# Will this change to a Trainium2 kernel pass its check?

The kernel runs 3 model parts in a row (siglip, confl, internlm) on the 8 cores of one Trainium2 chip. It is written with Tile and Bass and kept as a source tree under src/, which a build step joins into one file. The check builds it, runs it in the instruction-level simulator with the race detector on, and compares the outputs with a reference. The source before the change passes.

## The change

~~~diff
--- a/src/common/norm.py
+++ b/src/common/norm.py
@@ -1,11 +1,11 @@
 from concourse import mybir
-from src.common.order import aps, banks, sems, table
+from src.common.order import aps, banks, busy, sems, table
 OP, AF = mybir.AluOpType, mybir.ActivationFunctionType
 def over(row, K, W):
     return row.unsqueeze(1).to_broadcast([128, K, W])
 def spread(cols, W):
     return cols.unsqueeze(2).to_broadcast([128, cols.shape[1], W])
-def ln_columns(e, name, x, xm, K, W, gain, bias, eps, outs, t, bank, used, after):
+def ln_columns(e, x, xm, K, W, gain, bias, eps, outs, t, bank, used, after, spare=None):
     nc, c, A = e.nc, e.c, e.A
     pe, dv, ac = sems(e, "pe", "dv", "ac")
     D, cut = K * 128, K // 2
@@ -24,10 +24,14 @@
         (ac, 3 + on_act[0]): aps(*used["out"][0]), (ac, na - 1): aps(t.cen, t.cb, c.rs, *used["out"][1], *used["cols"]),
         (ac, na): aps(c.scrap),
     }
+    if spare is not None:
+        done[(pe, 3)] = banks(e, spare)
     with e.tc.tile_critical(done=done):
         for k in range(K):
             op = nc.tensor.matmul(mean, lhsT=c.ones_b[:], rhs=xm[:, k, :], start=k == 0, stop=k == K - 1)
         op.then_inc(pe, 1)
+        if spare is not None:
+            busy(e, spare, 4)
         nc.vector.wait_ge(pe, 1)
         for i, (a, b) in enumerate(half):
             nc.vector.scalar_tensor_tensor(cen[:, a:b, :], over(mean, b - a, W), -1.0 / D, x[:, a:b, :], op0=OP.mult, op1=OP.add).then_inc(dv, 1)
@@ -37,6 +41,8 @@
             for k in range(a, b):
                 op = nc.tensor.matmul(var, lhsT=c.ones_b[:], rhs=sq[:, k, :], start=k == 0, stop=k == K - 1)
         op.then_inc(pe, 1)
+        if spare is not None:
+            busy(e, spare, 8).then_inc(pe, 1)
         nc.scalar.wait_ge(pe, 2)
         nc.scalar.activation(rs, var, AF.Sqrt, bias=c.eps[:, eps : eps + 1], scale=1.0 / D).then_inc(ac, 1)
         nc.vector.wait_ge(ac, 3)
--- a/src/common/order.py
+++ b/src/common/order.py
@@ -12,12 +12,15 @@
     return [e.sem[n] for n in names]
 def table(e, func):
     return e.nc.scalar.activation(e.c.scrap[:, 1:2], e.c.scrap[:, 0:1], func)
+def busy(e, bank, n):
+    ones = e.c.ones_b
+    for _ in range(n):
+        op = e.nc.tensor.matmul(e.A.f32(bank, 512), lhsT=ones[:], rhs=ones[:, 0:1].to_broadcast([128, 512]), start=True, stop=True)
+    return op
 def keep_warm(e, bank, n):
-    pe, ones = e.sem["pe"], e.c.ones_b
-    with e.tc.tile_critical(done={(pe, 1): [ones[:], *banks(e, bank)]}):
-        for _ in range(n):
-            op = e.nc.tensor.matmul(e.A.f32(bank, 512), lhsT=ones[:], rhs=ones[:, 0:1].to_broadcast([128, 512]), start=True, stop=True)
-        op.then_inc(pe, 1)
+    pe = e.sem["pe"]
+    with e.tc.tile_critical(done={(pe, 1): [e.c.ones_b[:], *banks(e, bank)]}):
+        busy(e, bank, n).then_inc(pe, 1)
 def aps(*tensors):
     return [t[:] for t in tensors]
 def banks(e, *numbers):
--- a/src/common/proj.py
+++ b/src/common/proj.py
@@ -1,7 +1,7 @@
 from concourse import mybir
 from src.common.order import aps, banks, sems, table
 OP, AF = mybir.AluOpType, mybir.ActivationFunctionType
-def project(e, name, K, W, w, xb, out, copy, bank, used, recv=None, bias=None, src=None):
+def project(e, K, W, w, xb, out, copy, bank, used, recv=None, bias=None, src=None):
     nc, c, A = e.nc, e.c, e.A
     pe, dv, ac = sems(e, "pe", "dv", "ac")
     cut = K // 2
@@ -41,7 +41,7 @@
         for k in range(n):
             nc.tensor.transpose(ps[:, k, :], src[:, (k0 + k) * 128 : (k0 + k + 1) * 128], c.ident_b[0:W, 0:W])
         nc.vector.tensor_tensor(out[:, k0 : k0 + n, :], ps, bias[:, k0 : k0 + n].unsqueeze(2).to_broadcast([128, n, W]), OP.add)
-def back(e, name, src, K, W, out, bank, used):
+def back(e, src, K, W, out, bank, used):
     nc, c, A = e.nc, e.c, e.A
     pe, ac = sems(e, "pe", "ac")
     groups = [(k, min(8, K - k)) for k in range(0, K, 8)]
--- a/src/confl/conv.py
+++ b/src/confl/conv.py
@@ -10,10 +10,10 @@
 def gate(e):
     nc, s, A = e.nc, e.cf, e.A
     used = {"x": [s.xa, s.xaw], "out": [[s.hw0], [s.hw1]], "cols": [s.cols]}
-    norm.ln_columns(e, "cf_c_ln", s.xa, s.xaw, K, WW, vec(s, "g_c"), vec(s, "b_c"), 1, [s.hw0, s.hw1], Wide(s), [4, 5], used, AF.Sigmoid)
+    norm.ln_columns(e, s.xa, s.xaw, K, WW, vec(s, "g_c"), vec(s, "b_c"), 1, [s.hw0, s.hw1], Wide(s), [4, 5], used, AF.Sigmoid, spare=6)
     pe, dv, ac = sems(e, "pe", "dv", "ac")
     done = {
-        (pe, 4): aps(s.pw1, s.hw0, s.hw1, s.rows2, e.c.ident_b) + banks(e, 0, 1, 2, 3), (ac, 2): aps(s.sig) + banks(e, 0, 2),
+        (pe, 4): aps(s.pw1a, s.pw1b, s.hw0, s.hw1, s.rows2, e.c.ident_b) + banks(e, 0, 1, 2, 3), (ac, 2): aps(s.sig) + banks(e, 0, 2),
         (dv, 4): aps(s.sig, s.u, e.c.edge) + banks(e, 1, 3),
     }
     with e.tc.tile_critical(done=done):
@@ -24,7 +24,7 @@
                     m = 8 * i + 4 * g + j
                     for k in range(K):
                         h = (s.hw0, s.hw1)[k // 4][:, k % 4, :]
-                        nc.tensor.matmul(ps[:, j, :], lhsT=s.pw1[:, k, m * 128 : (m + 1) * 128], rhs=h, start=k == 0, stop=False)
+                        nc.tensor.matmul(ps[:, j, :], lhsT=(s.pw1a, s.pw1b)[k // 4][:, k % 4, m * 128 : (m + 1) * 128], rhs=h, start=k == 0, stop=False)
                     pick = e.c.ident_b[0:16, m : m + 1].to_broadcast([16, WW])
                     op = nc.tensor.matmul(ps[:, j, :], lhsT=s.rows2[0:16, :], rhs=pick, start=False, stop=True)
                 op.then_inc(pe, 1)
@@ -58,9 +58,9 @@
     nc, s = e.nc, e.cf
     nc.gpsimd.tensor_tensor(s.xb[:], s.xa[:, :, PAD : PAD + W], norm.spread(vec(s, "b_pw2"), W), OP.add)
     used = {"x": [s.cv, s.xm], "out": [[s.hn0], [s.hn1]], "cols": [s.cols]}
-    norm.ln_columns(e, "cf_dw_ln", s.cv, s.xm, K, W, vec(s, "g_dw"), vec(s, "b_dw"), 1, [s.hn0, s.hn1], s, [4, 5], used, AF.Silu)
+    norm.ln_columns(e, s.cv, s.xm, K, W, vec(s, "g_dw"), vec(s, "b_dw"), 1, [s.hn0, s.hn1], s, [4, 5], used, AF.Silu, spare=6)
     for i, hn in enumerate((s.hn0, s.hn1)):
         nc.scalar.activation(s.us[:, 4 * i : 4 * i + 4, :], hn[:], AF.Silu)
     used = {"src": [s.us], "x": [s.xb], "cols": [], "out": [s.xf], "copy": [s.xm]}
-    proj.project(e, "cf_pw2", K, W, s.pw2, s.xb, s.xf, s.xm, [2, 3], used, src=s.us)
+    proj.project(e, K, W, s.pw2, s.xb, s.xf, s.xm, [2, 3], used, src=s.us)
 
--- a/src/confl/load.py
+++ b/src/confl/load.py
@@ -49,9 +49,11 @@
     e.stream.load(s.wqkv, [(s.wqkv[:, :, j * 128 : (j + 1) * 128], blocks(i["confl_w_" + n])) for j, n in enumerate("qkv")])
 def weights_out(e):
     e.stream.whole((e.cf.wo, blocks(e.ins["confl_w_o"])))
-def weights_conv(e):
-    s, i = e.cf, e.ins
-    e.stream.whole((s.pw1, blocks(i["confl_w_pw1"])), (s.pw2, blocks(i["confl_w_pw2"])))
+def weights_pw1(e, half):
+    w = (e.cf.pw1a, e.cf.pw1b)[half]
+    e.stream.whole((w, blocks(e.ins["confl_w_pw1"])[:, 4 * half : 4 * half + 4, :]))
+def weights_pw2(e):
+    e.stream.whole((e.cf.pw2, blocks(e.ins["confl_w_pw2"])))
 def weights_ffn2(e):
     s, i = e.cf, e.ins
     e.stream.whole((s.f2up, blocks(i["confl_w_f2up"])), (s.f2down, blocks(i["confl_w_f2down"])))
--- a/src/confl/out.py
+++ b/src/confl/out.py
@@ -4,11 +4,12 @@
 from src.confl.ffn import vec
 AF = mybir.ActivationFunctionType
 def output(e):
-    nc, s = e.nc, e.cf
+    s = e.cf
     used = {"x": [s.xf, s.xm], "out": [[s.yT], [s.yT]], "cols": [s.cols]}
     outs = [s.yT[:, 0:4, :], s.yT[:, 4:8, :]]
-    norm.ln_columns(e, "cf_out_ln", s.xf, s.xm, K, W, vec(s, "g_out"), vec(s, "b_out"), 1, outs, s, [1, 2], used, AF.Exp)
-    proj.back(e, "cf_back", s.yT, K, W, s.yn, [5], {"src": s.yT, "out": s.yn})
+    norm.ln_columns(e, s.xf, s.xm, K, W, vec(s, "g_out"), vec(s, "b_out"), 1, outs, s, [1, 2], used, AF.Exp)
+    proj.back(e, s.yT, K, W, s.yn, [5], {"src": s.yT, "out": s.yn})
     e.X.gather(s.yall[:], s.yn[:])
-    nc.sync.dma_start(out=e.outs[1].rearrange("(r p) f -> p r f", p=64), in_=s.yall[:])
+def store(e):
+    e.nc.sync.dma_start(out=e.outs[1].rearrange("(r p) f -> p r f", p=64), in_=e.cf.yall[:])
 
--- a/src/confl/plan.py
+++ b/src/confl/plan.py
@@ -16,7 +16,8 @@
     "f1down": (W_B + 8192, [128, 4, 1024], BF),
     "wqkv": (W_C, [128, K, 384], BF),
     "wo": (W_C + 6144, [128, K, 1024], BF),
-    "pw1": (W_A + 16384, [128, K, 2048], BF),
+    "pw1a": (W_A + 16384, [128, 4, 2048], BF),
+    "pw1b": (W_A + 32768, [128, 4, 2048], BF),
     "pw2": (W_B, [128, K, 1024], BF),
     "f2up": (W_C, [128, K, 512], BF),
     "f2down": (W_C + 8192, [128, 4, 1024], BF),
@@ -31,7 +32,7 @@
     "hall1": (ACT + 13312, [128, 8, 4 * W], BF),
     **{f"hid{m}": (ACT + 22528 + 1024 * m, [128, 512], BF) for m in range(4)},
     "rall": (ACT + 18432, [128, 8, W], F32),
-    "xm": (ACT + 50432, [128, K, W], BF),
+    "xm": (ACT + 50464 - 32, [128, K, W], BF),
     "cb": (ACT + 51456, [128, K, W], BF),
     **{f"send{i}": (ACT + 27648 + 3072 * i, [128, 8, 192 if i < 2 else 128], BF) for i in range(3)},
     **{f"recv{i}": (ACT + 36864 + 3072 * i, [128, 8, 192 if i < 2 else 128], BF) for i in range(3)},
@@ -61,8 +62,8 @@
     "cbw": (ACT + 23776, [128, K, WW], BF),
     "hw0": (ACT + 25024, [128, 4, WW], BF),
     "hw1": (ACT + 25664, [128, 4, WW], BF),
-    "yT": (ACT + 47264, [128, K, W], BF),
-    "yn": (ACT + 48384, [64, 1024], BF),
+    "yT": (ACT + 31744, [128, K, W], BF),
+    "yn": (ACT + 48416, [64, 1024], BF),
     "yall": (MID, [64, 8, 1024], BF),
 }
 
--- a/src/confl/proj.py
+++ b/src/confl/proj.py
@@ -16,5 +16,5 @@
     s = e.cf
     used = {"src": [s.mixr, s.mixT], "x": [s.xw], "cols": [s.cols2], "out": [s.xa], "copy": [s.xaw]}
     bv = s.cols2[:, COL2["b_v"] : COL2["b_v"] + 8]
-    proj.project(e, "cf_proj", K, WW, s.wo, s.xw, s.xa, s.xaw, [0, 1, 2, 3], used, recv=s.mixr[:].rearrange("p r f -> p (r f)"), bias=bv, src=s.mixT)
+    proj.project(e, K, WW, s.wo, s.xw, s.xa, s.xaw, [0, 1, 2, 3], used, recv=s.mixr[:].rearrange("p r f -> p (r f)"), bias=bv, src=s.mixT)
 
--- a/src/internlm/load.py
+++ b/src/internlm/load.py
@@ -1,15 +1,19 @@
-from src.common import consts
 from src.common.stream import blocks
-def rows(e):
-    s, i = e.il, e.ins
-    e.stream.rows(s.rows, [(i["internlm_g_a"][:], 16, 128)])
-def vectors(e):
-    consts.columns(e, 6, e.il.cols, e.il.rows, 16)
+def gains(e):
+    s = e.il
+    e.stream.load(s.g16, [(s.g16[:, 8 * h : 8 * h + 8], e.ins["internlm_g_a"][1024 * h : 1024 * h + 1024].rearrange("(p j) -> p j", j=8)) for h in range(2)])
+    e.nc.gpsimd.tensor_copy(s.cols[:], s.g16[:])
 def angles(e):
     s = e.il
     e.stream.whole(*[(t, e.ins["internlm_" + n][:, :].to_broadcast([128, 64])) for n, t in (("cos", s.cos), ("sin", s.sin))])
-def weights(e):
+def weights_qkv(e):
     s, i = e.il, e.ins
-    e.stream.load(s.wqkv, [(s.wqkv[:, :, a : a + w], blocks(i["internlm_w_" + n])) for n, a, w in (("q", 0, 256), ("k", 256, 128), ("v", 384, 128))])
-    e.stream.whole((s.wo, blocks(i["internlm_w_o"])))
+    parts = []
+    for n, a, w in (("q", 0, 256), ("k", 256, 128), ("v", 384, 128)):
+        for half in range(2):
+            src = i["internlm_w_" + n][1024 * half : 1024 * half + 1024, :].rearrange("(p j) f -> p j f", j=8)
+            parts.append((s.wqkv[:, 8 * half : 8 * half + 8, a : a + w], src))
+    e.stream.load(s.wqkv, parts)
+def weights_out(e):
+    e.stream.whole((e.il.wo, blocks(e.ins["internlm_w_o"])))
 
--- a/src/internlm/plan.py
+++ b/src/internlm/plan.py
@@ -1,7 +1,7 @@
-from src.common.arena import ACT, BF, CONST, F32, KT, MID, W_A, W_C
+from src.common.arena import ACT, BF, CONST, F32, KT, MID, W_A, W_B, W_C
 W_B_FREE = MID + 16384
 PLAN = {
-    "rows": (MID + 11520, [128, 128], BF),
+    "g16": (W_A + 49408, [128, 16], BF),
     "cols": (CONST + 5952, [128, 16], F32),
     "cos": (W_A + 49152, [128, 64], BF),
     "sin": (W_A + 49280, [128, 64], BF),
@@ -27,7 +27,7 @@
     "mall": (ACT + 18688, [128, 8, 256], BF),
     "xres": (ACT + 22784, [128, 1024], BF),
     "y2": (ACT + 24832, [128, 256], BF),
-    "yall": (ACT + 25344, [128, 8, 256], BF),
+    "yall": (W_B + 4096, [128, 8, 256], BF),
     **{f"w{k}": (W_B_FREE + 1024 * k, [128, 512], BF) for k in range(8)},
     "tmp": (W_B_FREE + 8192, [128, 2, 512], F32),
 }
--- a/src/internlm/qkv.py
+++ b/src/internlm/qkv.py
@@ -15,6 +15,7 @@
     nc, s, A, y1 = e.nc, e.il, e.A, e.cf.yall
     pe, dv, ac, po = sems(e, "pe", "dv", "ac", "po")
     ssq = s.small[0:64, 0:2]
+    xn = s.xn[:].rearrange("p r (f j) -> p r f j", j=8)
     done = {
         (ac, 2): aps(y1), (ac, 3): aps(s.hT1, *s.stats) + banks(e, 1), (dv, 3): aps(y1, *s.stats), (dv, 4): aps(s.hT0) + banks(e, 0),
         (po, 1): aps(e.c.mhalf, *s.stats), (pe, 2): aps(s.xn, e.c.ident_b) + banks(e, 0, 1),
@@ -34,7 +35,7 @@
             for r in range(2):
                 nc.tensor.wait_ge(dv, 2 + r)
                 for k in range(4):
-                    op = nc.tensor.transpose(ps[:, k, r, :], s.xn[:, r, (4 * i + k) * 128 : (4 * i + k + 1) * 128], e.c.ident_b[0:64, 0:64])
+                    op = nc.tensor.transpose(ps[:, k, r, :], xn[:, r, :, 4 * i + k], e.c.ident_b[0:64, 0:64])
             op.then_inc(pe, 1)
         nc.vector.wait_ge(pe, 1)
         nc.vector.tensor_copy(s.hT0[:], A.bf(0, 4, 128)).then_inc(dv, 1)
--- a/src/schedule.py
+++ b/src/schedule.py
@@ -9,72 +9,78 @@
     sg_load.vectors(e)
     sg_load.weights(e)
     cf_load.rows(e)
-    il_load.rows(e)
     consts.edges(e)
     cf_load.weights_ffn1(e)
     sg_qkv.qkv(e)
     sg_attn.attention(e)
     sg_proj.residual_in(e)
     sg_ffn.prepare(e)
-    keep_warm(e, 6, 6)
+    keep_warm(e, 6, 3)
     sg_proj.project(e)
     cf_load.vectors(e)
-    il_load.vectors(e)
     cf_load.rotary(e)
     cf_ffn.prepare(e, "f1", e.cf.f1up, 6)
     e.stream.after(e.sg.hall1)
     cf_load.weights_qkv(e)
     cache.load_values(e, range(0, 2))
-    keep_warm(e, 7, 6)
     sg_ffn.up(e)
     cf_load.diagonals(e, range(0, 4))
     sg_ffn.down(e)
     cf_qkv.prepare(e)
-    keep_warm(e, 6, 6)
     sg_ffn.total(e)
 def confl(e):
     cf_ffn.norm_first(e)
-    sg_ffn.output(e)
-    keep_warm(e, 7, 12)
-    il_load.angles(e)
+    keep_warm(e, 7, 6)
+    e.stream.after(e.cf.hall1)
+    cf_load.weights_out(e)
+    cf_load.weights_pw1(e, 0)
     cf_ffn.first(e)
     cf_load.diagonals(e, range(4, 8))
-    keep_warm(e, 6, 10)
+    keep_warm(e, 6, 8)
     cf_ffn.total(e)
     cf_qkv.halo(e)
     cf_qkv.normed(e)
-    keep_warm(e, 7, 12)
+    keep_warm(e, 7, 8)
     e.stream.after(e.cf.hall1)
-    cf_load.weights_out(e)
-    cf_load.weights_conv(e)
+    cf_load.weights_pw1(e, 1)
+    cf_load.weights_pw2(e)
+    cache.load_keys(e, range(0, 8))
     cf_qkv.qkv(e)
     cf_attn.attention(e)
     cf_proj.window(e)
-    keep_warm(e, 7, 8)
+    keep_warm(e, 7, 6)
     cf_proj.project(e)
     e.stream.after(e.cf.mixr)
     cf_load.weights_ffn2(e)
-    cache.load_keys(e, range(0, 16))
+    cache.load_keys(e, range(8, 16))
     conv.gate(e)
     cache.load_values(e, range(2, 4))
+    il_load.gains(e)
+    il_load.angles(e)
+    il_load.weights_qkv(e)
     cf_ffn.prepare(e, "f2", e.cf.f2up, 0)
     conv.taps(e)
     conv.finish(e)
     e.pid_dve = e.nc.vector.partition_id()
     cf_ffn.norm_second(e)
-    cache.turn_keys(e, range(0, 6))
-    e.stream.after(e.cf.hall1)
-    il_load.weights(e)
+    cache.turn_keys(e, range(0, 3))
     cf_ffn.second(e)
-    cache.turn_keys(e, range(6, 9))
+    cache.turn_keys(e, range(3, 7))
+    il_qkv.merge(e, range(0, 4))
     cf_ffn.total(e)
-    il_qkv.merge(e, range(0, 8))
+    il_load.weights_out(e)
     cf_out.output(e)
-    cache.turn_keys(e, range(9, 16))
+    sg_ffn.turned(e)
+    cache.turn_keys(e, range(7, 13))
+    il_qkv.merge(e, range(4, 8))
 def internlm(e):
     il_qkv.norm(e)
+    sg_ffn.gather(e)
     il_qkv.residual(e)
+    cf_out.store(e)
+    sg_ffn.store(e)
     il_qkv.qkv(e)
+    cache.turn_keys(e, range(13, 16))
     il_attn.scores(e)
     il_attn.mix(e)
     il_out.output(e)
--- a/src/siglip/ffn.py
+++ b/src/siglip/ffn.py
@@ -19,9 +19,11 @@
 def total(e):
     s = e.sg
     f.total(e, [s.recv0, s.recv1, s.recv2], 1.0, s.xb, [s.yT], [s.xb])
-def output(e):
-    nc, s = e.nc, e.sg
-    proj.back(e, "sg_out", s.yT, K, W, s.yn, [5, 6], {"src": s.yT, "out": s.yn})
-    e.X.gather(s.yall[:], s.yn[:])
-    nc.sync.dma_start(out=e.outs[0].rearrange("(r p) f -> p r f", p=64), in_=s.yall[:])
+def turned(e):
+    s = e.sg
+    proj.back(e, s.yT, K, W, s.yn, [5, 6], {"src": s.yT, "out": s.yn})
+def gather(e):
+    e.X.gather(e.sg.yall[:], e.sg.yn[:])
+def store(e):
+    e.nc.sync.dma_start(out=e.outs[0].rearrange("(r p) f -> p r f", p=64), in_=e.sg.yall[:])
 
--- a/src/siglip/plan.py
+++ b/src/siglip/plan.py
@@ -1,4 +1,4 @@
-from src.common.arena import ACT, BF, CONST, F32, KT, MID, W_A
+from src.common.arena import ACT, BF, CONST, F32, MID, W_A, W_B
 from src.siglip.config import K, W
 PLAN = {
     "rows": (MID + 8192, [128, 128], BF),
@@ -33,7 +33,7 @@
     **{f"send{i}": (ACT + 27648 + 3072 * i, [128, 8, 192], BF) for i in range(3)},
     **{f"recv{i}": (ACT + 36864 + 3072 * i, [128, 8, 192], BF) for i in range(3)},
     "yT": (ACT + 47264, [128, K, W], BF),
-    "yn": (ACT + 48416, [64, 1152], BF),
-    "yall": (KT, [64, 8, 1152], BF),
+    "yn": (W_B, [64, 1152], BF),
+    "yall": (ACT + 28672, [64, 8, 1152], BF),
 }
 
--- a/src/siglip/proj.py
+++ b/src/siglip/proj.py
@@ -8,7 +8,7 @@
     nc, s = e.nc, e.sg
     recv = s.mixr[:].rearrange("p r f -> p (r f)")
     used = {"src": [s.mixr, s.mixT], "x": [s.xb], "cols": [s.cols], "out": [s.x1], "copy": [s.xm]}
-    proj.project(e, "sg_proj", K, W, s.wo, s.xb, s.x1, s.xm, [0, 1, 2, 3, 4], used, recv=recv, bias=s.cols[:, 54:63], src=s.mixT)
+    proj.project(e, K, W, s.wo, s.xb, s.x1, s.xm, [0, 1, 2, 3, 4], used, recv=recv, bias=s.cols[:, 54:63], src=s.mixT)
     norm.center(e, s.x1, s.xm, K, W, 0, [s.h0, s.h1], s.sq, [6, 7], {"x": [s.x1, s.xm], "sq": s.sq}, AF.Gelu_apprx_tanh)
     for h, every in ((s.h0, s.hall0), (s.h1, s.hall1)):
         e.X.gather(every[:], h[:].rearrange("p k t -> p (k t)"))
~~~

## Review

The change moves several tiles (siglip yn, yall; confl yT, yn; internlm yall), splits confl pw1 into pw1a and pw1b on the same bytes, replaces internlm rows by g16, and reorders loads and gathers. Which files make up the source tree?

~~~text
$ wc -l src/*
    1 src/NAME
  206 src/build.py
   45 src/common/arena.py
   94 src/common/attn.py
   45 src/common/consts.py
   16 src/common/exchange.py
   71 src/common/ffn.py
   23 src/common/fold.py
   86 src/common/norm.py
   24 src/common/order.py
   56 src/common/proj.py
   27 src/common/stream.py
   34 src/confl/attn.py
   13 src/confl/config.py
   65 src/confl/conv.py
   38 src/confl/ffn.py
   57 src/confl/load.py
   13 src/confl/out.py
   67 src/confl/plan.py
   19 src/confl/proj.py
   55 src/confl/qkv.py
   69 src/internlm/attn.py
   28 src/internlm/cache.py
    6 src/internlm/config.py
   14 src/internlm/load.py
   13 src/internlm/out.py
   33 src/internlm/plan.py
   79 src/internlm/qkv.py
   36 src/main.py
   84 src/schedule.py
   48 src/siglip/attn.py
    7 src/siglip/config.py
   26 src/siglip/ffn.py
   23 src/siglip/load.py
   44 src/siglip/norm_in.py
   38 src/siglip/plan.py
   16 src/siglip/proj.py
   31 src/siglip/qkv.py
 1650 total
~~~

The listing gave 38 files, with src/common/arena.py at 45 lines and the plans in src/siglip/plan.py, src/confl/plan.py and src/internlm/plan.py. What values do W_A, W_B, W_C, MID, KT and ACT have, and how does the arena place tiles that share bytes?

~~~text
$ cat -n src/common/arena.py | sed -n '1,45p'
1	from concourse import mybir
2	BF, F32 = mybir.dt.bfloat16, mybir.dt.float32
3	SIZE = {BF: 2, F32: 4}
4	BASE = 16512
5	TOTAL = 212_800
6	CONST = 0
7	W_A = 6144
8	W_B = 55872
9	W_C = 72256
10	KT = 96832
11	MID = 129600
12	ACT = 160320
13	def nbytes(shape, dtype):
14	    n = SIZE[dtype]
15	    for d in shape[1:]:
16	        n *= d
17	    return n
18	class Arena:
19	    def __init__(self, nc):
20	        self.nc, self.placed = nc, {}
21	        self.slab = nc.alloc_sbuf_tensor("slab", [128, TOTAL + 32], mybir.dt.uint8)
22	        self.bank = [nc.alloc_psum_tensor(f"bank{i}", [128, 512], F32) for i in range(8)]
23	    def place(self, name, shape, dtype, offset):
24	        end = offset + nbytes(shape, dtype)
25	        assert offset % 32 == 0 and end <= TOTAL, (name, offset, end)
26	        self.placed[name] = (offset, end)
27	        return self.nc.alloc_sbuf_tensor_at(name, list(shape), dtype, offset=BASE + offset)
28	    def place_all(self, plan, prefix=""):
29	        return Placed({k: self.place(prefix + k, s, d, o) for k, (o, s, d) in plan.items()})
30	    def f32(self, b, *shape):
31	        return view(self.bank[b][:], shape)
32	    def bf(self, b, *shape):
33	        return view(self.bank[b][:].bitcast(BF), shape)
34	class Placed:
35	    def __init__(self, tensors):
36	        self.__dict__.update(tensors)
37	def view(ap, shape):
38	    n = 1
39	    for d in shape:
40	        n *= d
41	    ap = ap[:, 0:n]
42	    if len(shape) == 1:
43	        return ap
44	    names = "abcd"[: len(shape)]
45	    return ap.rearrange(f"p ({' '.join(names)}) -> p {' '.join(names)}", **dict(zip(names, shape)))
~~~

The arena gives W_A 6144, W_B 55872, W_C 72256, KT 96832, MID 129600 and ACT 160320; place() only checks alignment and the end, with no overlap check. Which bytes do the confl tiles take before the change?

~~~text
$ cat -n src/confl/plan.py | sed -n '1,67p'
1	from src.common.arena import ACT, BF, CONST, F32, MID, W_A, W_B, W_C
2	from src.confl.config import K, W, WW
3	PLAN = {
4	    "rows": (MID + 8448, [128, 128], BF),
5	    "rows2": (W_C + 22528, [128, 128], BF),
6	    "rows3": (MID + 8704, [128, 128], BF),
7	    "cst": (MID + 8960, [128, 2, 4, 32], BF),
8	    "rep": (MID + 9472, [128, 2, 4, 128], BF),
9	    "cols": (CONST + 2432, [128, 128], F32),
10	    "cols2": (CONST + 2944, [128, 36], F32),
11	    "b16": (CONST + 5664, [128, 128], BF),
12	    "taps": (CONST + 3104, [128, 120], F32),
13	    "cos": (CONST + 3584, [128, 512], BF),
14	    "sin": (CONST + 4608, [128, 512], BF),
15	    "f1up": (W_B, [128, K, 512], BF),
16	    "f1down": (W_B + 8192, [128, 4, 1024], BF),
17	    "wqkv": (W_C, [128, K, 384], BF),
18	    "wo": (W_C + 6144, [128, K, 1024], BF),
19	    "pw1": (W_A + 16384, [128, K, 2048], BF),
20	    "pw2": (W_B, [128, K, 1024], BF),
21	    "f2up": (W_C, [128, K, 512], BF),
22	    "f2down": (W_C + 8192, [128, 4, 1024], BF),
23	    **{f"diag{k}": (MID + 3840 * k, [128, 15, 128], BF) for k in range(8)},
24	    "xf": (ACT, [128, K, W], F32),
25	    "xb": (ACT + 2048, [128, K, W], F32),
26	    "cen": (ACT + 4096, [128, K, WW], F32),
27	    "sq": (ACT + 6592, [128, K, WW], BF),
28	    "h0": (ACT + 7840, [128, 4, W], BF),
29	    "h1": (ACT + 8352, [128, 4, W], BF),
30	    "hall0": (ACT + 9216, [128, 8, 4 * W], BF),
31	    "hall1": (ACT + 13312, [128, 8, 4 * W], BF),
32	    **{f"hid{m}": (ACT + 22528 + 1024 * m, [128, 512], BF) for m in range(4)},
33	    "rall": (ACT + 18432, [128, 8, W], F32),
34	    "xm": (ACT + 50432, [128, K, W], BF),
35	    "cb": (ACT + 51456, [128, K, W], BF),
36	    **{f"send{i}": (ACT + 27648 + 3072 * i, [128, 8, 192 if i < 2 else 128], BF) for i in range(3)},
37	    **{f"recv{i}": (ACT + 36864 + 3072 * i, [128, 8, 192 if i < 2 else 128], BF) for i in range(3)},
38	    "hs": (ACT + 17408, [128, K, 14], F32),
39	    "halo": (ACT + 22528, [128, 10, K, 14], F32),
40	    "qraw": (ACT + 27648, [128, 2, 512], BF),
41	    "qk": (ACT + 29696, [128, 2, 512], BF),
42	    "t1": (ACT + 31744, [128, 2, 512], BF),
43	    "t2": (ACT + 36864, [128, 2, 512], BF),
44	    "v": (ACT + 40960, [128, 4, 2, 65], BF),
45	    "P": (ACT + 17856, [128, 3, 512], BF),
46	    "small": (ACT + 20928, [128, 64], F32),
47	    "PT": (ACT + 31744, [128, 2, 4, 526], BF),
48	    "mixs": (ACT + 42016, [78, 8, 128], BF),
49	    "vT": (ACT + 44064, [128, 512], BF),
50	    "mixr": (ACT + 45088, [78, 8, 128], BF),
51	    "mixT": (ACT + 21184, [128, K, WW], BF),
52	    "xw": (ACT + 31744, [128, K, WW], F32),
53	    "xa": (ACT + 34240, [128, K, WW], F32),
54	    "sig": (ACT + 36736, [128, K, WW], F32),
55	    "u": (ACT + 39232, [128, K, WW], BF),
56	    "cv": (ACT + 27648, [128, K, W], F32),
57	    "hn0": (ACT + 29696, [128, 4, W], BF),
58	    "hn1": (ACT + 30208, [128, 4, W], BF),
59	    "us": (ACT + 40480, [128, K, W], BF),
60	    "xaw": (ACT + 22528, [128, K, WW], BF),
61	    "cbw": (ACT + 23776, [128, K, WW], BF),
62	    "hw0": (ACT + 25024, [128, 4, WW], BF),
63	    "hw1": (ACT + 25664, [128, 4, WW], BF),
64	    "yT": (ACT + 47264, [128, K, W], BF),
65	    "yn": (ACT + 48384, [64, 1024], BF),
66	    "yall": (MID, [64, 8, 1024], BF),
67	}
~~~

With the new offset, confl yn ends at ACT+50464 and meets xm at ACT+50432. Which bytes do the internlm tiles take?

~~~text
$ cat -n src/internlm/plan.py | sed -n '1,33p'
1	from src.common.arena import ACT, BF, CONST, F32, KT, MID, W_A, W_C
2	W_B_FREE = MID + 16384
3	PLAN = {
4	    "rows": (MID + 11520, [128, 128], BF),
5	    "cols": (CONST + 5952, [128, 16], F32),
6	    "cos": (W_A + 49152, [128, 64], BF),
7	    "sin": (W_A + 49280, [128, 64], BF),
8	    "wqkv": (W_A + 32768, [128, 16, 512], BF),
9	    "wo": (W_C + 16384, [128, 16, 256], BF),
10	    **{f"KT{c}": (KT + 2048 * c, [128, 8, 128], BF) for c in range(16)},
11	    **{f"V{c}": (W_A + 8192 * c, [128, 32, 128], BF) for c in range(4)},
12	    "xn": (ACT, [64, 2, 1024], BF),
13	    "small": (ACT + 4096, [128, 128], F32),
14	    "hT0": (ACT + 4608, [128, 4, 128], BF),
15	    "hT1": (ACT + 5632, [128, 4, 128], BF),
16	    "qr": (ACT + 8704, [128, 3, 128], F32),
17	    "t1": (ACT + 10240, [128, 3, 128], F32),
18	    "t2": (ACT + 11776, [128, 3, 128], F32),
19	    "vb": (ACT + 13824, [128, 128], BF),
20	    "qT": (ACT + 14080, [128, 2, 128], BF),
21	    "st": (ACT + 14592, [128, 2, 128], F32),
22	    "pf": (ACT + 15616, [128, 2, 128], F32),
23	    "pb": (ACT + 16640, [128, 2, 128], BF),
24	    "PT": (ACT + 17152, [128, 2, 128], BF),
25	    "pdiag": (ACT + 17664, [128, 2, 128], BF),
26	    "mixT": (ACT + 18176, [128, 256], BF),
27	    "mall": (ACT + 18688, [128, 8, 256], BF),
28	    "xres": (ACT + 22784, [128, 1024], BF),
29	    "y2": (ACT + 24832, [128, 256], BF),
30	    "yall": (ACT + 25344, [128, 8, 256], BF),
31	    **{f"w{k}": (W_B_FREE + 1024 * k, [128, 512], BF) for k in range(8)},
32	    "tmp": (W_B_FREE + 8192, [128, 2, 512], F32),
33	}
~~~

The internlm plan puts wqkv at W_A+32768, KT0..15 from KT+0, V0..V3 from W_A, and xn at ACT of shape 64 by 2 by 1024. How does src/internlm/qkv.py use xn, cols and wqkv, and does the permuted order f*8+j agree with the new loads?

~~~text
$ cat -n src/internlm/qkv.py | sed -n '1,79p'
1	from concourse import mybir
2	from src.common.order import aps, banks, sems
3	from src.internlm.config import EPS
4	OP, AF = mybir.AluOpType, mybir.ActivationFunctionType
5	def merge(e, blocks):
6	    nc, s, (dv,) = e.nc, e.il, sems(e, "dv")
7	    n = len(blocks)
8	    with e.tc.tile_critical(done={(dv, 2 * n): aps(s.wqkv, s.cols, s.tmp, *[s.w[k] for k in blocks])}):
9	        for i, k in enumerate(blocks):
10	            tmp = s.tmp[:, i % 2, :]
11	            nc.vector.tensor_scalar(tmp, s.wqkv[:, 8 + k, :], s.cols[:, 8 + k : 9 + k], None, op0=OP.mult).then_inc(dv, 1)
12	            nc.vector.wait_ge(dv, 2 * i + 1)
13	            nc.vector.scalar_tensor_tensor(s.w[k][:], s.wqkv[:, k, :], s.cols[:, k : k + 1], tmp, op0=OP.mult, op1=OP.add).then_inc(dv, 1)
14	def norm(e):
15	    nc, s, A, y1 = e.nc, e.il, e.A, e.cf.yall
16	    pe, dv, ac, po = sems(e, "pe", "dv", "ac", "po")
17	    ssq = s.small[0:64, 0:2]
18	    done = {
19	        (ac, 2): aps(y1), (ac, 3): aps(s.hT1, *s.stats) + banks(e, 1), (dv, 3): aps(y1, *s.stats), (dv, 4): aps(s.hT0) + banks(e, 0),
20	        (po, 1): aps(e.c.mhalf, *s.stats), (pe, 2): aps(s.xn, e.c.ident_b) + banks(e, 0, 1),
21	    }
22	    with e.tc.tile_critical(done=done):
23	        for r in range(2):
24	            nc.scalar.activation(s.xn[:, r, :], y1[:, 6 + r, :], AF.Square, accum_out=ssq[:, r : r + 1]).then_inc(ac, 1)
25	        nc.vector.wait_ge(ac, 2)
26	        nc.vector.tensor_scalar(ssq, ssq, 1.0 / 1024, EPS, op0=OP.mult, op1=OP.add).then_inc(dv, 1)
27	        nc.gpsimd.wait_ge(dv, 1)
28	        nc.gpsimd.tensor_tensor(ssq, ssq, e.c.mhalf[0:64, 0:2], OP.pow).then_inc(po, 1)
29	        nc.vector.wait_ge(po, 1)
30	        for r in range(2):
31	            nc.vector.tensor_scalar(s.xn[:, r, :], y1[:, 6 + r, :], ssq[:, r : r + 1], None, op0=OP.mult).then_inc(dv, 1)
32	        for i, hT in enumerate((s.hT0, s.hT1)):
33	            ps = A.bf(i, 4, 2, 64)
34	            for r in range(2):
35	                nc.tensor.wait_ge(dv, 2 + r)
36	                for k in range(4):
37	                    op = nc.tensor.transpose(ps[:, k, r, :], s.xn[:, r, (4 * i + k) * 128 : (4 * i + k + 1) * 128], e.c.ident_b[0:64, 0:64])
38	            op.then_inc(pe, 1)
39	        nc.vector.wait_ge(pe, 1)
40	        nc.vector.tensor_copy(s.hT0[:], A.bf(0, 4, 128)).then_inc(dv, 1)
41	        nc.scalar.wait_ge(pe, 2)
42	        nc.scalar.copy(s.hT1[:], A.bf(1, 4, 128)).then_inc(ac, 1)
43	def residual(e):
44	    s = e.il
45	    for r in range(2):
46	        e.nc.sync.dma_start(out=s.xres[64 * r : 64 * r + 64, :], in_=e.cf.yall[:, 6 + r, :])
47	def qkv(e):
48	    nc, s, A = e.nc, e.il, e.A
49	    pe, dv, ac = sems(e, "pe", "dv", "ac")
50	    new = s.small[:, 8:10]
51	    done = {
52	        (pe, 3): aps(s.hT0, s.hT1, *s.w, s.qr, e.c.ident_f) + banks(e, 2, 3, 4), (ac, 1): aps(s.vb) + banks(e, 3),
53	        (dv, 5): aps(s.qT, s.t2, s.cos, s.sin) + banks(e, 2, 4), (dv, 7): aps(s.qr, s.t1, *s.stats),
54	    }
55	    with e.tc.tile_critical(done=done):
56	        for bank, a, b in ((2, 0, 384), (3, 384, 512)):
57	            for k in range(8):
58	                hT = (s.hT0, s.hT1)[k // 4][:, k % 4, :]
59	                op = nc.tensor.matmul(A.f32(bank, b - a), lhsT=hT, rhs=s.w[k][:, a:b], start=k == 0, stop=k == 7)
60	            op.then_inc(pe, 1)
61	        nc.scalar.wait_ge(pe, 2)
62	        nc.scalar.copy(s.vb[:], A.f32(3, 128)).then_inc(ac, 1)
63	        raw = A.f32(2, 3, 2, 64)
64	        t1, t2, qr = (x[:].rearrange("p n (c f) -> p n c f", c=2) for x in (s.t1, s.t2, s.qr))
65	        nc.vector.wait_ge(pe, 1)
66	        for t, tab in ((t1, s.cos), (t2, s.sin)):
67	            nc.vector.tensor_tensor(t, raw, tab[:].unsqueeze(1).unsqueeze(1).to_broadcast([128, 3, 2, 64]), OP.mult).then_inc(dv, 1)
68	        nc.vector.wait_ge(dv, 2)
69	        nc.vector.tensor_tensor(qr[:, :, 0, :], t1[:, :, 0, :], t2[:, :, 1, :], OP.subtract).then_inc(dv, 1)
70	        nc.vector.tensor_tensor(qr[:, :, 1, :], t1[:, :, 1, :], t2[:, :, 0, :], OP.add).then_inc(dv, 1)
71	        nc.tensor.wait_ge(dv, 4)
72	        for g in range(2):
73	            op = nc.tensor.transpose(A.f32(4, 2, 128)[:, g, :], s.qr[:, g, :], e.c.ident_f[:])
74	        op.then_inc(pe, 1)
75	        nc.vector.wait_ge(pe, 3)
76	        nc.vector.tensor_copy(s.qT[:], A.f32(4, 2, 128)).then_inc(dv, 1)
77	        nc.vector.tensor_tensor(s.t1[:, 0:2, :], s.qr[:, 0:2, :], s.qr[:, 2:3, :].to_broadcast([128, 2, 128]), OP.mult).then_inc(dv, 1)
78	        nc.vector.wait_ge(dv, 6)
79	        nc.vector.tensor_reduce(new, s.t1[:, 0:2, :], axis=mybir.AxisListType.X, op=OP.add).then_inc(dv, 1)
~~~

The new loads put row 1024h+8p+j at partition p, block 8h+j, gains likewise, and the new transpose takes feature 8f+j, so both orders agree on lines 9 to 13 and 37. Which semaphores and plans does src/main.py set up?

~~~text
$ cat -n src/main.py | sed -n '1,36p'
1	from src.common import consts
2	from src.common.arena import Arena
3	from src.common.exchange import Exchange
4	from src.common.order import allocate
5	from src.common.stream import Stream
6	from src.confl.config import SHARDS as CF_SHARDS
7	from src.confl.plan import PLAN as CF_PLAN
8	from src.internlm.config import SHARDS as IL_SHARDS
9	from src.internlm.plan import PLAN as IL_PLAN
10	from src.schedule import run
11	from src.siglip.config import SHARDS as SG_SHARDS
12	from src.siglip.plan import PLAN as SG_PLAN
13	ALL = ("core_a", "core_b", "hbm")
14	class Env:
15	    pass
16	def input_shard_spec():
17	    return {k: tuple(ALL if d else None for d in dims) for k, dims in {**SG_SHARDS, **CF_SHARDS, **IL_SHARDS}.items()}
18	def tile_stack_siglip_confl_internlm_kernel(tc, ins, outs):
19	    nc = tc.nc
20	    e = Env()
21	    e.tc, e.nc, e.ins, e.outs = tc, nc, ins, outs
22	    e.A = Arena(nc)
23	    e.c, e.sg, e.cf = e.A.place_all(consts.PLAN), e.A.place_all(SG_PLAN, "sg_"), e.A.place_all(CF_PLAN, "cf_")
24	    e.il = e.A.place_all(IL_PLAN, "il_")
25	    arrivals = [getattr(s, n) for s in (e.sg, e.cf) for n in ("mixr", "hall0", "hall1", "rall", "recv0", "recv1", "recv2", "yall")] + [e.cf.halo, e.il.mall, e.il.yall]
26	    e.il.KT, e.il.V = [getattr(e.il, f"KT{c}") for c in range(16)], [getattr(e.il, f"V{c}") for c in range(4)]
27	    e.il.w = [getattr(e.il, f"w{k}") for k in range(8)]
28	    e.il.stats = [e.il.small]
29	    e.cf.diag = [getattr(e.cf, f"diag{k}") for k in range(8)]
30	    allocate(e)
31	    e.stream = Stream(e)
32	    with tc.manual_schedule():
33	        consts.build(e)
34	        with tc.collective(replica_groups=[list(range(8))], shared_outs=[t[:] for t in arrivals], sems=29) as cc:
35	            e.X = Exchange(cc)
36	            run(e)
~~~

Main lists both yall tiles, all recv tiles and il.yall as shared_outs. How does the exchange issue its gathers, and against which semaphores?

~~~text
$ cat -n src/common/exchange.py | sed -n '1,16p'
1	class Exchange:
2	    def __init__(self, cc):
3	        self.cc, self.used = cc, 0
4	    def _sem(self):
5	        self.used += 1
6	        return self.cc.sems[self.used - 1]
7	    def gather(self, every, mine):
8	        sem = self._sem()
9	        inc = self.cc.remote_dma_broadcast_einops(every, mine, remote_sem=sem, repeat="R p f -> S p R f")
10	        self.cc.wait_inc(sem, inc, acquire=[every])
11	    def scatter(self, recv, send):
12	        sem = self._sem()
13	        inc = self.cc.remote_dma_broadcast_einops(
14	            recv.rearrange("p r f -> p (r f)"), send.rearrange("p s f -> p (s f)"), remote_sem=sem, rearrange="R p (S f) -> S p (R f)", sizes={"S": 8}
15	        )
16	        self.cc.wait_inc(sem, inc, acquire=[recv])
~~~

A gather is remote_dma_broadcast_einops plus wait_inc with acquire. The moved sg yall covers ACT+28672 to ACT+47104, over confl recv0 to recv2, send1 and the new yT. Where does lib define the broadcast, wait_inc and tile_critical?

~~~text
$ grep -rnE 'def (remote_dma|wait_inc|tile_critical|collective|keepalive_nop|_?acquire|_?release|manual_schedule|alloc_semaphore)|shared_outs|class .*[Cc]ollective' lib/concourse
(library or docs, not printed)
~~~

The grep pointed to tile.py line 603 for the collective context. On which engine does a broadcast run, and does a wait stand ahead of later broadcasts?

~~~text
$ cat -n lib/concourse/tile.py | sed -n '603,682p'
(library or docs, not printed)
~~~

tile.py says that the transfers of one collective issue on the Pool queue, kept in program order by a token, while its wait markers on its own slots execute nothing unless block_collective=True, which src/common/exchange.py does not pass. A Pool instruction that follows the cf yall arrivals could hold the moved sg send back; norm lines 24 to 28 of src/internlm/qkv.py give one, dv 1 behind ac 2. In src/common/norm.py, which pe values are waited on, and what does done name for x, xm and ones_b?

~~~text
$ cat -n src/common/norm.py | sed -n '8,60p'
8	def ln_columns(e, name, x, xm, K, W, gain, bias, eps, outs, t, bank, used, after):
9	    nc, c, A = e.nc, e.c, e.A
10	    pe, dv, ac = sems(e, "pe", "dv", "ac")
11	    D, cut = K * 128, K // 2
12	    half = ((0, cut), (cut, K))
13	    cen, cb, sq, rs = t.cen[:, 0:K, 0:W], t.cb[:, 0:K, 0:W], t.sq[:, 0:K, 0:W], c.rs[:, 0:W]
14	    mean, var = A.f32(bank[0], W), A.f32(bank[1], W)
15	    on_dve = [2, (K - cut + 1) // 2]
16	    on_act = [cut - 2, K - cut - on_dve[1]]
17	    nd, na = 5 + sum(on_dve), 4 + sum(on_act)
18	    done = {
19	        (pe, 1): aps(c.ones_b, *used["x"]) + banks(e, bank[0]),
20	        (pe, 2): aps(t.sq, c.ones_b) + banks(e, bank[1]),
21	        (dv, 2): aps(*used["x"]) + banks(e, bank[0]),
22	        (dv, 4 + on_dve[0]): aps(*used["out"][0]), (dv, nd): aps(t.cen, t.cb, c.rs, *used["out"][1], *used["cols"]),
23	        (ac, 3): aps(t.sq, c.eps) + banks(e, bank[1]),
24	        (ac, 3 + on_act[0]): aps(*used["out"][0]), (ac, na - 1): aps(t.cen, t.cb, c.rs, *used["out"][1], *used["cols"]),
25	        (ac, na): aps(c.scrap),
26	    }
27	    with e.tc.tile_critical(done=done):
28	        for k in range(K):
29	            op = nc.tensor.matmul(mean, lhsT=c.ones_b[:], rhs=xm[:, k, :], start=k == 0, stop=k == K - 1)
30	        op.then_inc(pe, 1)
31	        nc.vector.wait_ge(pe, 1)
32	        for i, (a, b) in enumerate(half):
33	            nc.vector.scalar_tensor_tensor(cen[:, a:b, :], over(mean, b - a, W), -1.0 / D, x[:, a:b, :], op0=OP.mult, op1=OP.add).then_inc(dv, 1)
34	            nc.scalar.wait_ge(dv, i + 1)
35	            nc.scalar.activation(sq[:, a:b, :], cen[:, a:b, :], AF.Square).then_inc(ac, 1)
36	            nc.tensor.wait_ge(ac, i + 1)
37	            for k in range(a, b):
38	                op = nc.tensor.matmul(var, lhsT=c.ones_b[:], rhs=sq[:, k, :], start=k == 0, stop=k == K - 1)
39	        op.then_inc(pe, 1)
40	        nc.scalar.wait_ge(pe, 2)
41	        nc.scalar.activation(rs, var, AF.Sqrt, bias=c.eps[:, eps : eps + 1], scale=1.0 / D).then_inc(ac, 1)
42	        nc.vector.wait_ge(ac, 3)
43	        nc.vector.reciprocal(rs, rs).then_inc(dv, 1)
44	        n, m = 3, 3
45	        for i, (a, b) in enumerate(half):
46	            nc.vector.wait_ge(dv, 3)
47	            nc.vector.tensor_tensor(cb[:, a:b, :], cen[:, a:b, :], over(rs, b - a, W), OP.mult).then_inc(dv, 1)
48	            n += 1
49	            nc.vector.wait_ge(dv, n)
50	            nc.scalar.wait_ge(dv, n)
51	            for k in range(a, b):
52	                o, g, bb = outs[i][:, k - a, :], gain[:, k : k + 1], bias[:, k : k + 1]
53	                if k - a < on_dve[i]:
54	                    nc.vector.tensor_scalar(o, cb[:, k, :], g, bb, op0=OP.mult, op1=OP.add).then_inc(dv, 1)
55	                else:
56	                    nc.scalar.activation(o, cb[:, k, :], AF.Identity, bias=bb, scale=g).then_inc(ac, 1)
57	            n += on_dve[i]
58	        table(e, after).then_inc(ac, 1)
59	def center(e, x, xm, K, W, eps, outs, sq, bank, used, after):
60	    nc, c, A = e.nc, e.c, e.A
~~~

What do the docs say of done and reused semaphores?

~~~text
$ grep -rnE 'done=|done map|`done`|tile_critical' docs
(library or docs, not printed)
~~~

The grep pointed to lines 118 to 170 of docs/trainium-docs/programming-models/02-tile.md, where counts are relative to entry. Does a later section on the same semaphore wait for the earlier one?

~~~text
$ cat -n docs/trainium-docs/programming-models/02-tile.md | sed -n '118,176p'
(library or docs, not printed)
~~~

The document says that tensors put on shared bytes by alloc_sbuf_tensor_at under different names are aliases, and that Tile orders accesses to them in ordinary code and where a section's body meets other code, though not inside one body. It also says that a body's own increments of a semaphore listed in done= come after an earlier section has reached its full count on it, which does not hold for increments from other cores. So local overlaps between sections are likely ordered. Does the changed kernel complete the check without a race?

## Verdict

1. The change splits pw1, reorders loads, permutes the internlm contraction, fills bank 6 during two norms and delays the siglip gather.
2. Local overlaps (yn to ACT+50464 on xm at ACT+50432, yT on send1, wqkv on pw1b): by 02-tile.md lines 151 to 157 Tile orders aliases placed under different names in ordinary code and between a body and the code around it, and the bodies of sections that list the same semaphore in done= increment it one after the other (increments from other cores excepted).
3. sg yT must survive to turned(): cf mixr ends at 45088+2048=47136, cf recv2 at 43008+2048=45056, new cf yn starts at 48416, where sg yT ends (47264+1152).
4. Heaviest risk: sg yall (ACT+28672 to ACT+47104) is written remotely over peers' recv tiles and yT. The wait markers here execute nothing themselves, but Pool in il norm (lines 24 to 28) waits dv 1, after ac 2, which reads cf yall. The peers' yn follows their back, norm and total, so those reads are over.
5. il yall at W_B+4096 starts past sg yn (W_B+2304).
6. Weights, gains and transposes use the same row 1024h+8p+j, so sums agree.
7. busy adds pe 3 after pe 2; waits stop at 2, and done gives bank 6 at 3.
8. Loads and gains point back in program order, so no cycle appears.
9. Open but light: the strided transpose operand and the unread center and fold code. The kernel likely passes.

Forecast: passes.

## The check

~~~text
tile_stack_siglip_confl_internlm.py: 36 modules, 1507 lines
Relative error of output 0 in the simulator: 3.685e-03
Relative error of output 1 in the simulator: 5.438e-03
Relative error of output 2 in the simulator: 6.715e-03
1 passed
~~~

## What the pass rests on

The check passed with three relative errors below 0.7 percent, so no race was reported. The lines show the moved siglip send behind norm, whose Pool instruction waits for dv 1. Does safety rest on that place in the program order?

In src/schedule.py sg_ffn.gather stands after il_qkv.norm. Norm's Pool instruction waits for dv 1, which follows the Scalar reads of cf yall and thus the arrivals from all cores. These show that the peers have finished with the recv tiles and cf yT at ACT+28672 to ACT+47104. With the gather placed ahead of norm, the send should wait only for this core's own accesses. Its remote writes can then meet a peer's reads in total or back, which nothing orders, a data race.

~~~diff
--- a/src/schedule.py
+++ b/src/schedule.py
@@ -74,8 +74,8 @@
     cache.turn_keys(e, range(7, 13))
     il_qkv.merge(e, range(4, 8))
 def internlm(e):
+    sg_ffn.gather(e)
     il_qkv.norm(e)
-    sg_ffn.gather(e)
     il_qkv.residual(e)
     cf_out.store(e)
     sg_ffn.store(e)
~~~

The build likely succeeds and the race detector raises RaceCondition on a remote write of sg_yall against a peer's access to a confl recv tile, send tile or yT.

~~~text
tile_stack_siglip_confl_internlm.py: 36 modules, 1507 lines
E   concourse.bass_interp.WorkerRaceCondition: Worker process crashed during simulation: 1 (exit code 1), 2 (exit code 1), 3 (exit code 1), 4 (exit code 1), 5 (exit code 1), 6 (exit code 1), 7 (exit code 1), 8 (exit code 1)
E   Worker 1 raised bass_rust.RaceCondition: Multi-core race on timed_kernel/sg_yall_148: prior op issued by core 0, current op issued by core 2 (detected on core 0)
E   WRITE(timed_kernel/sg_yall_148) without proper synchronization with prior op READ(timed_kernel/cf_send1_193) that updates DMAHOSTGEN3_88 to 96, but this WRITE only waited on DMAHOSTGEN3_88 >= 80. The prior op reads the source of core 0's remote-DMA group 23: 7 of 8 directions arrived; core 0 semaphore 165: arrival value 2, this WRITE is ordered after 0; core 3 semaphore 165: arrival value 10, this WRITE is ordered after 0; core 2 semaphore 165: arrival value 10, this WRITE is ordered after 16; core 1 semaphore 165: arrival value 10, this WRITE is ordered after 0; core 7 semaphore 165: arrival value 12, this WRITE is ordered after 0; core 6 semaphore 165: arrival value 10, this WRITE is ordered after 0; core 5 semaphore 165: arrival value 12, this WRITE is ordered after 0 (semaphore values counted in increments since the start of the program).
E   Prior Instruction I-3095 :  PL RemoteDMABroadcastHostgenTriggerAnt wait:S[DMAHOSTGEN0_88]>=96 out=[dt.bfloat16@timed_kernel/cf_recv1_196_set:[[1536, 128], [1, 1536]]] in=[dt.bfloat16@timed_kernel/cf_send1_193_set:[[1536, 128], [1, 1536]]] contiguous_bytes=384 remote_sem=165 remote_sem_name=collective_22_88 local_sem_update=SyncUpdate(sync_type='semaphore', id=178, ant_name='DMAHOSTGEN3_88', update_mode='sem-add-imm', update_value=16, update_reg=None) src_stride_d=384 src_stride_i=262144 src_stride_j=0 dst_stride_s=384 dst_stride_i=262144 dst_stride_j=0 dim_i=128 dim_j=1 dst_shared=False cce=0 cce_dtype=0 replica_group_size=8 port_peer_only=False  layer=timed_kernel
E   Current Instruction I-3420 :  PL RemoteDMABroadcastHostgenTriggerAnt wait:S[SP_sequencer_88]>=4 out=[dt.bfloat16@timed_kernel/sg_yall_148_set:[[9216, 64], [1, 9216]]] in=[dt.bfloat16@timed_kernel/sg_yn_147_set:[[1152, 64], [1, 1152]]] contiguous_bytes=2304 remote_sem=168 remote_sem_name=collective_25_88 local_sem_update=SyncUpdate(sync_type='semaphore', id=177, ant_name='DMAHOSTGEN2_88', update_mode='sem-add-imm', update_value=16, update_reg=None) src_stride_d=0 src_stride_i=262144 src_stride_j=0 dst_stride_s=2304 dst_stride_i=262144 dst_stride_j=0 dim_i=64 dim_j=1 dst_shared=False cce=0 cce_dtype=0 replica_group_size=8 port_peer_only=False  layer=timed_kernel
E   Prior READ AP: PhysicalAccessPattern(ap=[[1536, 128], [1, 192]], offset=1152, dtype=dt.bfloat16, dynamic_ap_info=None, memref='timed_kernel/cf_send1_193', memsetref='timed_kernel/cf_send1_193_set', shape_register=None, bass_ap=None)
E   Current WRITE AP: PhysicalAccessPattern(ap=[[9216, 64], [1, 1152]], offset=2304, dtype=dt.bfloat16, dynamic_ap_info=None, memref='timed_kernel/sg_yall_148', memsetref='timed_kernel/sg_yall_148_set', shape_register=None, bass_ap=None)
E   Shadow view of prior READ:1045
E   Shadow view of current WRITE:2394
E   Prior Instruction Traceback:
E     File "test_sim_stack_siglip_confl_internlm.py", line 1161, in test_tile_stack_siglip_confl_internlm
E       _rtest()
E     File "test_sim_stack_siglip_confl_internlm.py", line 867, in test_tile_stack_siglip_confl_internlm
E       _ret = tile_stack_siglip_confl_internlm_kernel(tc, ins, outs)
E     File "src/main.py:36, in tile_stack_siglip_confl_internlm_kernel
E       schedule__run(e)
E     File "src/schedule.py:89, in schedule__run
E       schedule__confl(e)
E     File "src/schedule.py:67, in schedule__confl
E       confl_ffn__second(e)
E     File "src/confl/ffn.py:38, in confl_ffn__second
E       confl_ffn__up_down(e, "f2", e.cf.f2up, e.cf.f2down)
E     File "src/confl/ffn.py:25, in confl_ffn__up_down
E       common_ffn__down(e, hid, confl_config__FF, down, [s.send0, s.send1, s.send2], [s.recv0, s.recv1, s.recv2])
E     File "src/common/ffn.py:53, in common_ffn__down
E       e.X.scatter(recv[i][:], piece[:])
E     File "src/common/exchange.py:13, in scatter
E       inc = self.cc.remote_dma_broadcast_einops(
E     File "concourse/tile.py", line 989, in remote_dma_broadcast_einops
E     File "concourse/bass.py", line 830, in remote_dma_broadcast_einops
E   Current Instruction Traceback:
E     File "test_sim_stack_siglip_confl_internlm.py", line 1161, in test_tile_stack_siglip_confl_internlm
E       _rtest()
E     File "test_sim_stack_siglip_confl_internlm.py", line 867, in test_tile_stack_siglip_confl_internlm
E       _ret = tile_stack_siglip_confl_internlm_kernel(tc, ins, outs)
E     File "src/main.py:36, in tile_stack_siglip_confl_internlm_kernel
E       schedule__run(e)
E     File "src/schedule.py:90, in schedule__run
...
E       trigger = self.tc.nc.gpsimd.remote_dma_broadcast_einops(
E     File "concourse/bass.py", line 830, in remote_dma_broadcast_einops
E   (The other workers' errors are in this exception's `raised`, and on stderr.)
1 failed
~~~

## Why

In src/schedule.py the changed kernel calls sg_ffn.gather after il_qkv.norm. Norm's Pool instruction in src/internlm/qkv.py waits for dv 1, behind ac 2, whose Scalar instructions read cf yall, gathered from all cores. Each core sends its cf yn after its cf_ffn.total, which reads the scattered recv tiles. With only the two calls swapped, the check raised RaceCondition: core 2's write of sg_yall against the read of cf_send1 by core 0's remote send. The swap shows that the place behind norm matters; it does not isolate the Pool wait from the rest of norm, nor the other moved tiles. In these runs the siglip gather onto bytes of cf send1 raced ahead of norm and passed behind it; the source before the change kept sg yall at KT, apart from send1, and passed.

Read before the verdict: src/common/arena.py:1-45, src/confl/plan.py:1-67, src/internlm/plan.py:1-33, src/internlm/qkv.py:1-79, src/main.py:1-36, src/common/exchange.py:1-16, lib/concourse/tile.py:603-682, src/common/norm.py:8-60, docs/trainium-docs/programming-models/02-tile.md:118-176.
